# Will this change to a Trainium2 kernel pass its check?

The kernel runs 3 model parts in a row (gptneo, yuan, nllbd) on the 8 cores of one Trainium2 chip. It is written with Tile and Bass and kept as a source tree under src/, which a build step joins into one file. The check builds it, runs it in the instruction-level simulator with the race detector on, and compares the outputs with a reference. The source before the change passes.

## The change

~~~diff
--- a/src/schedule.py
+++ b/src/schedule.py
@@ -49,18 +49,23 @@
             turned.append(keys.turn_chunk(k, c, landed[c], free))
         warm.run(k, WARM_BANK, 48)
         tiles, root = y_norm.run(k)
-        qk, v, projected = project.run(k, tiles, root)
+        q = rope.rotated(k, 0, project.scaled(k, "q", project.product(k, "q", tiles), root))
         turned.append(keys.turn_chunk(k, AHEAD, landed[AHEAD], free))
-        qt, new = rope.run(k, qk)
-        k.pool.wait(projected)
-        memory.clear(k)
+        qt = rope.turned(k, q)
+        key = rope.rotated(k, 2, project.scaled(k, "k", project.product(k, "k", tiles), root))
+        new = rope.new_scores(k, key)
         emptied, kept = [], []
         for c in range(CHUNKS):
             if len(turned) < CHUNKS:
                 turned.append(keys.turn_chunk(k, len(turned), landed[len(turned)], free))
             scored = scores.chunk(k, c, turned[c][0], qt, emptied, kept)
         landed = [y_loads.cache(k, "v", c, (turned[c][1],)) for c in range(CHUNKS)]
-        normed, diag = soften.rows(k, kept[-1], new)
+        s = soften.folded(k, kept[-1])
+        projected = project.product(k, "v", tiles, emptied)
+        normed, diag = soften.rows(k, s, new)
+        v = project.scaled(k, "v", projected, root)
+        k.pool.wait(projected)
+        memory.clear(k)
         weights = soften.columns(k, normed)
         values.begin(k, v, diag)
         for c in range(CHUNKS):
--- a/src/yuan/config.py
+++ b/src/yuan/config.py
@@ -10,7 +10,7 @@
 SCALE = 0.088388348
 KEY_BANKS = (0, 1, 2, 3)
 TURN_BANKS = (6, 7)
-QK_BANK, V_BANK, Q_BANK = 4, 5, 6
+PROJECT_BANKS, Q_BANK = {"q": 4, "k": 6, "v": 5}, 7
 SCORE_BANKS = (4, 5)
 FOLD_BANK, BACK_BANKS = 6, (7, 4)
 MIX_BANKS = (0, 1)
--- a/src/yuan/project.py
+++ b/src/yuan/project.py
@@ -1,18 +1,17 @@
-from src.common.kinds import FN, OP
-from src.yuan.config import QK_BANK, TILES, V_BANK
-def run(k, tiles, root):
-    nc, pe, act, dve = k.nc, k.pe, k.act, k.dve
-    h, w = k.sb("y_h"), [k.sb("y_w" + n) for n in "qkv"]
-    out = [k.bank(QK_BANK)[:, 0:256], k.bank(QK_BANK)[:, 256:512], k.bank(V_BANK)[:, 0:256]]
+from src.common.kinds import FN
+from src.yuan.config import PROJECT_BANKS, TILES
+def product(k, name, tiles, after=()):
+    out = k.bank(PROJECT_BANKS[name])[:, 0:256]
+    k.pe.wait(*after)
     for t in range(TILES):
-        pe.wait(tiles[t])
-        for i in range(3):
-            m = nc.tensor.matmul(out=out[i], lhsT=h[:, t, :], rhs=w[i][:, t, :], start=t == 0 and i != 1, stop=t == TILES - 1, skip_group_check=True)
-    done, r = pe.mark(m), k.sb("y_stat")[:, 2:3]
-    k.ends(done, "y_wq", "y_wk", "y_wv")
-    act.wait(done, root)
-    qk = act.mark(nc.scalar.activation(out=k.sb("y_qk")[:].rearrange("p a b c -> p (a b c)"), in_=k.bank(QK_BANK), func=FN.Copy, scale=r))
-    dve.wait(done, root)
-    v = dve.mark(nc.vector.tensor_scalar(out=k.sb("y_vnew")[:].rearrange("p a b -> p (a b)"), in0=out[2], scalar1=r, scalar2=None, op0=OP.mult))
-    return qk, v, done
+        k.pe.wait(tiles[t])
+        m = k.nc.tensor.matmul(out=out, lhsT=k.sb("y_h")[:, t, :], rhs=k.sb("y_w" + name)[:, t, :], start=t == 0, stop=t == TILES - 1)
+    p = k.pe.mark(m)
+    k.ends(p, "y_w" + name)
+    return p
+def scaled(k, name, ready, root):
+    dest = {"q": k.sb("y_qk")[:, 0:2], "k": k.sb("y_qk")[:, 2:4], "v": k.sb("y_vnew")}[name]
+    dest = dest[:].rearrange("p a b -> p (a b)") if name == "v" else dest.rearrange("p a b c -> p (a b c)")
+    k.act.wait(ready, root)
+    return k.act.mark(k.nc.scalar.activation(out=dest, in_=k.bank(PROJECT_BANKS[name])[:, 0:256], func=FN.Copy, scale=k.sb("y_stat")[:, 2:3]))
 
--- a/src/yuan/rope.py
+++ b/src/yuan/rope.py
@@ -1,24 +1,28 @@
 from src.common import turn
 from src.common.kinds import OP
 from src.yuan.config import Q_BANK, SCALE
-def run(k, ready):
-    nc, dve = k.nc, k.dve
-    qk, t1, t2, rot, stat, angle = (k.sb(n) for n in ("y_qk", "y_t1", "y_t2", "y_rot", "y_stat", "turn"))
-    cos, sin = (angle[:, a:a + 64].unsqueeze(1).unsqueeze(1).broadcast_to([128, 4, 2, 64]) for a in (0, 64))
+def rotated(k, at, ready):
+    nc, dve, heads = k.nc, k.dve, slice(at, at + 2)
+    x, t1, t2, rot, angle = (k.sb(n) for n in ("y_qk", "y_t1", "y_t2", "y_rot", "turn"))
+    cos, sin = (angle[:, a:a + 64].unsqueeze(1).unsqueeze(1).broadcast_to([128, 2, 2, 64]) for a in (0, 64))
     dve.wait(ready)
-    dve.mark(nc.vector.tensor_tensor(out=t1[:], in0=qk[:], in1=cos, op=OP.mult))
-    dve.wait(dve.mark(nc.vector.tensor_tensor(out=t2[:], in0=qk[:], in1=sin, op=OP.mult)))
-    dve.mark(nc.vector.tensor_tensor(out=rot[:, :, 0, :], in0=t1[:, :, 0, :], in1=t2[:, :, 1, :], op=OP.subtract))
-    turned = dve.mark(nc.vector.tensor_tensor(out=rot[:, :, 1, :], in0=t1[:, :, 1, :], in1=t2[:, :, 0, :], op=OP.add))
-    k.pe.wait(turned)
-    q = turn.blocks(k, Q_BANK, [rot[:, i].rearrange("p a b -> p (a b)") for i in range(2)])
-    dve.wait(q)
-    pq = k.half(Q_BANK)[:, 0:256].rearrange("e (h t) -> e h t", h=2)
-    qt = dve.mark(nc.vector.tensor_copy(out=k.sb("y_qt")[:].rearrange("e t h -> e h t"), in_=pq))
+    dve.mark(nc.vector.tensor_tensor(out=t1[:, heads], in0=x[:, heads], in1=cos, op=OP.mult))
+    dve.wait(dve.mark(nc.vector.tensor_tensor(out=t2[:, heads], in0=x[:, heads], in1=sin, op=OP.mult)))
+    dve.mark(nc.vector.tensor_tensor(out=rot[:, heads, 0, :], in0=t1[:, heads, 0, :], in1=t2[:, heads, 1, :], op=OP.subtract))
+    return dve.mark(nc.vector.tensor_tensor(out=rot[:, heads, 1, :], in0=t1[:, heads, 1, :], in1=t2[:, heads, 0, :], op=OP.add))
+def turned(k, ready):
+    rot = k.sb("y_rot")
+    k.pe.wait(ready)
+    k.dve.wait(turn.blocks(k, Q_BANK, [rot[:, i].rearrange("p a b -> p (a b)") for i in range(2)]))
+    source = k.half(Q_BANK)[:, 0:256].rearrange("e (h t) -> e h t", h=2)
+    return k.dve.mark(k.nc.vector.tensor_copy(out=k.sb("y_qt")[:].rearrange("e t h -> e h t"), in_=source))
+def new_scores(k, ready):
+    nc, dve, rot, stat = k.nc, k.dve, k.sb("y_rot"), k.sb("y_stat")
+    dve.wait(ready)
     for i in range(2):
-        new = dve.mark(nc.vector.scalar_tensor_tensor(
-            out=t1[:, 0:1].rearrange("p a b c -> p (a b c)"), in0=rot[:, i].rearrange("p a b -> p (a b)"), scalar=-SCALE,
+        p = dve.mark(nc.vector.scalar_tensor_tensor(
+            out=k.sb("y_t1")[:, 0:1].rearrange("p a b c -> p (a b c)"), in0=rot[:, i].rearrange("p a b -> p (a b)"), scalar=-SCALE,
             in1=rot[:, 2 + i].rearrange("p a b -> p (a b)"), op0=OP.mult, op1=OP.mult, accum_out=stat[:, 4 + i:5 + i]))
-        dve.wait(new)
-    return qt, new
+        dve.wait(p)
+    return p
 
--- a/src/yuan/soften.py
+++ b/src/yuan/soften.py
@@ -1,18 +1,21 @@
-from src.common import turn, warm
+from src.common import turn
 from src.common.kinds import AX, FN, OP
 from src.yuan.config import BACK_BANKS, FOLD_BANK, GROUPS, PACK, RUN, SCALE, SPAN
-def rows(k, kept, new):
-    nc, pe, act, dve = k.nc, k.pe, k.act, k.dve
-    s = k.bank(FOLD_BANK)[:, 0:256].rearrange("p (a h s) -> p a h s", a=RUN, h=2)
+def scores(k):
+    return k.bank(FOLD_BANK)[:, 0:256].rearrange("p (a h s) -> p a h s", a=RUN, h=2)
+def folded(k, kept):
+    s = scores(k)
+    k.pe.wait(kept)
+    for a in range(RUN):
+        for n in ("y_high", "y_low"):
+            m = k.nc.tensor.matmul(out=s[:, a].rearrange("p h s -> p (h s)"), lhsT=k.sb(n)[:, a].rearrange("p n b -> p (n b)"), rhs=k.sb("fold")[:],
+                                   start=a == 0 and n == "y_high", stop=a == RUN - 1 and n == "y_low", skip_group_check=True)
+    return k.pe.mark(m)
+def rows(k, ready, new):
+    nc, act, dve, s = k.nc, k.act, k.dve, scores(k)
     e, pn, dg, stat = k.sb("y_pe"), k.sb("y_pn"), k.sb("y_dg"), k.sb("y_stat")
     fresh, top, low, gap, total = (stat[:, a:a + 2] for a in (4, 6, 8, 10, 12))
-    pe.wait(kept)
-    for a in range(RUN):
-        for n in ("y_high", "y_low"):
-            m = nc.tensor.matmul(out=s[:, a].rearrange("p h s -> p (h s)"), lhsT=k.sb(n)[:, a].rearrange("p n b -> p (n b)"), rhs=k.sb("fold")[:],
-                                 start=a == 0 and n == "y_high", stop=a == RUN - 1 and n == "y_low", skip_group_check=True)
-    dve.wait(pe.mark(m), new)
-    warm.run(k, BACK_BANKS[0], 12)
+    dve.wait(ready, new)
     dve.wait(dve.mark(nc.vector.tensor_reduce(out=top, in_=s.rearrange("p a h s -> p h a s"), axis=AX.XY, op=OP.max)))
     p = dve.mark(nc.vector.scalar_tensor_tensor(out=low, in0=top, scalar=-SCALE, in1=fresh, op0=OP.mult, op1=OP.min))
     dve.wait(p)
~~~

## Review

The diff reorders src/schedule.py around rope, project, soften and memory.clear, and moves banks in src/yuan/config.py. Which statements stand before and after the changed hunk in src/schedule.py, and which modules do they call for the banks, the pool engine and the tile memory?

~~~text
$ cat -n src/schedule.py | sed -n '1,80p'
1	from src.common import consts, vectors, warm
2	from src.common.exchange import Exchange
3	from src.common.kernel import Kernel
4	from src.gptneo import down, loads as g_loads, norm as g_norm, plan as g_plan, reduce, up
5	from src.gptneo.config import TURN_BANKS
6	from src.nllbd.config import CQ_BANK, UP_BANKS, WARM_BANK
7	from src.nllbd import claim, cross, finish, loads as n_loads, memory, mlp, plan as n_plan, residual, rows, self_in, self_mix
8	from src.yuan import keys, loads as y_loads, norm as y_norm, out, plan as y_plan, project, rope, scores, soften, values
9	from src.yuan.config import AHEAD, CHUNKS, EARLY
10	def shards(cols, rows, vec):
11	    heads = (None, cols[1], None, None)
12	    return {**g_loads.shards(cols, rows, vec), **y_loads.shards(cols, heads), **n_loads.shards(cols, rows, vec)}
13	def run(tc, ins, outs, stack):
14	    k = Kernel(tc, ins, outs, stack)
15	    nc = tc.nc
16	    consts.place(k.arena)
17	    vectors.place(k.arena)
18	    g_plan.place(k.arena)
19	    y_plan.place(k.arena)
20	    n_plan.place(k.arena)
21	    x = Exchange(k, stack, ["parts0", "y0", "mix", "y1", "mixa", "mixc", "parts1", "y2"], 8)
22	    with k.stage("gptneo"):
23	        landed = g_loads.inputs(k)
24	        ups, downs = g_loads.weights(k)
25	        small = vectors.load_early(k)
26	        ident = consts.make(k)
27	        late = vectors.load_late(k)
28	        k.table("exp")
29	        spread = vectors.spread_early(k, small, ident, TURN_BANKS[1])
30	        h = g_norm.run(k, landed, spread, ident)
31	        k.table("gelu")
32	        hid, up_read = up.run(k, h, ups)
33	        key_loads = [y_loads.cache(k, "k", c, (up_read,)) for c in range(AHEAD)]
34	        y_loads.weights(k)
35	        k.table("exp")
36	        vectors.spread_late(k, late, TURN_BANKS[0])
37	        down.run(k, hid, downs)
38	    x.swap_rows(k.arena.peek("parts0")[:], k.arena.peek("g_part")[:])
39	    free, turned = {}, []
40	    with k.stage("yuan_keys"):
41	        landed = key_loads + [y_loads.cache(k, "k", c, ()) for c in range(AHEAD, CHUNKS)]
42	        for c in range(EARLY):
43	            turned.append(keys.turn_chunk(k, c, landed[c], free))
44	    with k.stage("gptneo_sum"):
45	        reduce.run(k)
46	    x.gather_rows(k.arena.peek("y0")[:], k.arena.peek("g_ys")[:])
47	    with k.stage("yuan"):
48	        for c in range(EARLY, AHEAD):
49	            turned.append(keys.turn_chunk(k, c, landed[c], free))
50	        warm.run(k, WARM_BANK, 48)
51	        tiles, root = y_norm.run(k)
52	        qk, v, projected = project.run(k, tiles, root)
53	        turned.append(keys.turn_chunk(k, AHEAD, landed[AHEAD], free))
54	        qt, new = rope.run(k, qk)
55	        k.pool.wait(projected)
56	        memory.clear(k)
57	        emptied, kept = [], []
58	        for c in range(CHUNKS):
59	            if len(turned) < CHUNKS:
60	                turned.append(keys.turn_chunk(k, len(turned), landed[len(turned)], free))
61	            scored = scores.chunk(k, c, turned[c][0], qt, emptied, kept)
62	        landed = [y_loads.cache(k, "v", c, (turned[c][1],)) for c in range(CHUNKS)]
63	        normed, diag = soften.rows(k, kept[-1], new)
64	        weights = soften.columns(k, normed)
65	        values.begin(k, v, diag)
66	        for c in range(CHUNKS):
67	            mixed = values.chunk(k, c, landed[c], weights)
68	            if c % values.HALF == values.HALF - 1:
69	                values.finish(k, c // values.HALF, mixed)
70	        y_loads.out_weights(k, mixed)
71	        n_loads.memory(k, (projected, scored, kept[-1]))
72	        warm.run(k, WARM_BANK, 44)
73	    x.gather(k.arena.peek("mix")[:], k.arena.peek("y_mt")[:].rearrange("e h t -> e (h t)"))
74	    with k.stage("yuan_out"):
75	        claim.run(k)
76	        out.run(k)
77	        memory_turned = memory.turned(k)
78	        residual.begin(k)
79	        memory.projected(k, memory_turned)
80	    x.gather(k.arena.peek("y1")[:], k.arena.peek("y_ys")[:])
~~~

Inside the hunk stand y_norm.run, keys.turn_chunk, scores.chunk and values.begin, and after it n_loads.memory; line 19 places yuan's tiles through y_plan, imported on line 8 from src.yuan. Now that product v runs after the scores, y_h, y_wv, y_t1, y_rot and y_stat live differently: where does src/yuan/plan.py place them, and which tiles share their bytes?

~~~text
$ cat -n src/yuan/plan.py | sed -n '1,60p'
1	from src.common.kinds import BF, F32
2	from src.yuan.config import BLOCKS, CHUNKS, GROUPS, PACK, RUN, SPAN
3	KB = 1024
4	def place(arena):
5	    arena.plan("flow", 0, *((f"y_kv{c}", [128, BLOCKS, 128], BF) for c in range(CHUNKS)))
6	    arena.plan("keys", 0, ("y_kt", [128, CHUNKS * BLOCKS, 128], BF))
7	    arena.plan("keys", 44 * KB, ("y_pn", [128, RUN, PACK, 2, SPAN], BF))
8	    arena.plan("near", 0, *((f"y_w{n}", [128, 16, 256], BF) for n in "qkvo"))
9	    arena.plan("near", 16 * KB, ("y_blk", [128, PACK, 2, RUN, GROUPS], BF))
10	    arena.plan("work", 0, ("y_h", [128, 16, 128], BF), ("y_qk", [128, 4, 2, 64], F32), ("y_t1", [128, 4, 2, 64], F32), ("y_t2", [128, 4, 2, 64], F32),
11	               ("y_rot", [128, 4, 2, 64], BF), ("y_qt", [128, 128, 2], BF), ("y_dg", [128, 2, 128], BF), ("y_pe", [128, RUN, 2, SPAN], F32),
12	               ("y_mt", [128, 2, 128], BF), ("y_vnew", [128, 2, 128], BF), ("y_ys", [128, 256], BF))
13	    arena.plan("work", 0, ("y_high", [128, RUN, GROUPS, PACK], BF), ("y_low", [128, RUN, GROUPS, PACK], BF))
14	    arena.plan("near", 0, ("y_own0", [128, BLOCKS, PACK, 2], F32), ("y_own1", [128, BLOCKS, PACK, 2], F32), ("y_sum", [128, BLOCKS, PACK], F32))
15	    arena.plan("work", 6 * KB, ("y_sq1", [128, 1024], BF), ("y_sq2", [128, 1024], BF))
16	    arena.plan("fixed", 7 * KB - 64, ("y_stat", [128, 16], F32))
17	    arena.plan("mail", 8 * KB, ("mix", [128, 8, 256], BF), ("y1", [128, 8, 256], BF))
~~~

Lines 10 and 13 of src/yuan/plan.py start y_h and y_high both at offset 0 of work; lines 8, 9 and 14 set the y_w tiles, y_blk and y_own0 in near. Product v would read y_h and y_wv after the scores. Open hazards: those overlaps, banks 4 to 7, stale waits. Which lines of src/yuan/scores.py, called on schedule line 61, write y_high, y_low, y_blk, y_own0 and emptied?

~~~text
$ cat -n src/yuan/scores.py | sed -n '1,60p'
1	from src.common.kinds import OP
2	from src.yuan.config import BLOCKS, CHUNKS, PACK, PER_CHUNK, RUN, SCORE_BANKS
3	def chunk(k, c, keys, queries, emptied, kept):
4	    nc, dve, pool, kt, qt = k.nc, k.dve, k.pool, k.sb("y_kt"), k.sb("y_qt")
5	    out = k.bank(SCORE_BANKS[c % 2])[:, 0:BLOCKS * RUN].rearrange("p (n q) -> p n q", q=RUN)
6	    k.pe.wait(queries, *keys, *emptied[c - 2:c - 1] if c > 1 else ())
7	    for j in range(BLOCKS):
8	        group = c * PER_CHUNK + j // RUN
9	        m = nc.tensor.matmul(out=out[:, j, :], lhsT=kt[:, c * BLOCKS + j, :], rhs=qt[:, group * PACK:group * PACK + PACK, :].rearrange("e b h -> e (b h)"),
10	                             start=j == 0, stop=j == BLOCKS - 1, skip_group_check=True)
11	    p = k.pe.mark(m)
12	    own = k.sb(f"y_own{c % 2}")
13	    dve.wait(p, *kept[c - 2:c - 1] if c > 1 else ())
14	    mine = k.sb("blocks")[:].unsqueeze(1).broadcast_to([128, BLOCKS, RUN])
15	    emptied.append(dve.mark(nc.vector.tensor_tensor(out=own[:].rearrange("p n b h -> p n (b h)"), in0=out, in1=mine, op=OP.mult)))
16	    lane, engine = (dve, nc.vector) if c == CHUNKS - 1 else (pool, nc.gpsimd)
17	    score = k.sb("y_sum")
18	    lane.wait(emptied[-1], *kept[-1:])
19	    lane.wait(lane.mark(engine.tensor_tensor(out=score[:], in0=own[:, :, :, 0], in1=own[:, :, :, 1], op=OP.add)))
20	    score = score[:].rearrange("p (n a) b -> p n a b", a=RUN)
21	    high, low = (k.sb(n)[:, :, c * PER_CHUNK:c * PER_CHUNK + PER_CHUNK, :].rearrange("p a n b -> p n a b") for n in ("y_high", "y_low"))
22	    lane.wait(lane.mark(engine.tensor_copy(out=high, in_=score)))
23	    kept.append(lane.mark(engine.tensor_tensor(out=low, in0=score, in1=high, op=OP.subtract)))
24	    return p
~~~

Lines 10 and 13 of src/yuan/plan.py start y_h and y_high both at offset 0 of work, while the diff moves the read of y_h for product v behind the scores. Which lines of src/ define arena.plan, arena.peek, k.sb and k.ends, so that it can be read how offsets become addresses and tile lifetimes?

~~~text
$ grep -rnE 'def (plan|peek|sb|ends|bank|half|stage|wait|mark|place)\b' src
src/gptneo/plan.py:2:def place(arena):
src/nllbd/plan.py:3:def place(arena):
src/common/arena.py:21:    def plan(self, region, at, *rows):
src/common/arena.py:30:    def peek(self, name):
src/common/lane.py:12:    def mark(self, instruction):
src/common/lane.py:16:    def wait(self, *points):
src/common/consts.py:5:def place(arena):
src/common/vectors.py:8:def place(arena):
src/common/kernel.py:21:    def ends(self, point, *names):
src/common/kernel.py:32:    def stage(self, name):
src/build.py:181:    def place(name):
src/yuan/values.py:4:def bank(k, half):
src/yuan/plan.py:4:def place(arena):
~~~

Scores lines 14 to 23 write y_own, y_sum, y_high and y_low on dve or pool, the low half last, and emptied is a dve point; y_blk is not written there. The definition grep pointed to src/common/kernel.py 21 and 32. How do k.sb, k.ends and k.stage open and close a tile such as y_h or y_high, and how are overlapping tiles ordered?

~~~text
$ cat -n src/common/kernel.py | sed -n '1,80p'
1	from contextlib import contextmanager
2	from src.common.arena import Arena
3	from src.common.banks import Banks
4	from src.common.lane import Lane
5	from src.common.stream import Stream
6	class Kernel:
7	    def __init__(self, tc, ins, outs, stack):
8	        nc = tc.nc
9	        self.tc, self.nc, self.ins, self.outs = tc, nc, ins, outs
10	        self.arena, self.banks = Arena(nc, stack), Banks(nc)
11	        self.sb, self.bank, self.half = self.arena.__getitem__, self.banks.floats, self.banks.halves
12	        self.pe, self.act = Lane(tc, "pe", nc.tensor), Lane(tc, "act", nc.scalar)
13	        self.dve, self.pool = Lane(tc, "dve", nc.vector), Lane(tc, "pool", nc.gpsimd)
14	        self.sp = Lane(tc, "sp", nc.sync)
15	        self.lanes = [self.pe, self.act, self.dve, self.pool, self.sp]
16	        self.section, self.done = 0, None
17	        self.stream = Stream(self)
18	        self.tables = {"exp": "natural_log_exp_and_others", "gelu": "gelu_apprx_tanh_and_others"}
19	    def lists(self, point, *tensors):
20	        self.done.setdefault((point.sem, point.value), []).extend(t[:] for t in tensors)
21	    def ends(self, point, *names):
22	        self.named.update(names)
23	        self.lists(point, *(self.arena.peek(n) for n in names))
24	    def set_apart(self):
25	        if (self.dve.sem, self.dve.count) in self.done:
26	            self.dve.mark(self.nc.vector.memset(self.sb("pad")[:, 0:1], 0.0))
27	        if (self.act.sem, self.act.count) in self.done:
28	            self.act.mark(self.nc.scalar.copy(out=self.sb("pad")[:, 1:2], in_=self.sb("eps")[:, 0:1]))
29	    def table(self, which):
30	        self.nc.scalar.preload_act_table_set(self.tables[which])
31	    @contextmanager
32	    def stage(self, name):
33	        self.section += 1
34	        self.done, self.named = {}, set()
35	        for lane in self.lanes:
36	            lane.restart(self.section)
37	        self.stream.restart()
38	        self.arena.used.clear()
39	        self.banks.used.clear()
40	        with self.tc.tile_critical(name=name, done=self.done):
41	            yield
42	            self.set_apart()
43	            last = [(lane.sem, lane.count) for lane in self.lanes if lane.count]
44	            used = [self.arena.peek(n) for n in sorted(self.arena.used - self.named)] + [self.banks.banks[i] for i in sorted(self.banks.used)]
45	            for key in last:
46	                self.done.setdefault(key, []).extend(t[:] for t in used)
~~~

src/common/kernel.py lines 40 to 46 show yields inside one tile_critical per stage, with the tensors listed at points; nothing there orders y_h against y_high inside a stage. The grep pointed to src/common/arena.py 21 and 30. Does plan give every row list its own start at region plus offset, so that y_h and y_high on work 0 really share bytes, and how large are the regions?

~~~text
$ cat -n src/common/arena.py | sed -n '1,60p'
1	from concourse import mybir
2	from src.common.kinds import BF, F32
3	KB = 1024
4	REGIONS = {
5	    "flow": 64 * KB,
6	    "keys": 64 * KB,
7	    "near": 32 * KB,
8	    "mail": 24 * KB,
9	    "work": 16 * KB,
10	    "fixed": 7 * KB,
11	}
12	WIDTH = {BF: 2, F32: 4}
13	class Arena:
14	    def __init__(self, nc, stack):
15	        hold = stack.enter_context(nc.sbuf_tensor("arena", [128, sum(REGIONS.values())], mybir.dt.uint8))
16	        self.nc, self.start, self.tensors, self.used = nc, {}, {}, set()
17	        at = nc.lookup_mloc(hold).addr
18	        assert at % 32 == 0
19	        for region, size in REGIONS.items():
20	            self.start[region], at = at, at + size
21	    def plan(self, region, at, *rows):
22	        for name, shape, dtype in rows:
23	            size = WIDTH[dtype]
24	            for n in shape[1:]:
25	                size *= n
26	            size = -(-size // 32) * 32
27	            assert at + size <= REGIONS[region], f"{name} ends at {at + size} of {region}"
28	            self.tensors[name] = self.nc.alloc_sbuf_tensor_at(name, shape, dtype, offset=self.start[region] + at)
29	            at += size
30	    def peek(self, name):
31	        return self.tensors[name]
32	    def __getitem__(self, name):
33	        self.used.add(name)
34	        return self.tensors[name]
~~~

src/common/arena.py lines 21 to 29 give each plan call its own start, so y_h and y_high share bytes from work offset 0. The diff also puts product k in bank 6, listed in TURN_BANKS, waiting on tiles alone. Which engine empties the banks in keys.turn_chunk, and what does free make PE wait on?

~~~text
$ grep -rnE . src/yuan/keys.py
1:from src.common import evac, turn
2:from src.yuan.config import BLOCKS, EARLY, KEY_BANKS
3:EMPTIES = "DADAD"
4:PER_BANK = 8
5:def turn_chunk(k, c, landed, free):
6:    kv, kt = k.sb(f"y_kv{c}"), k.sb("y_kt")
7:    k.pe.wait(landed)
8:    points = []
9:    for j in range(BLOCKS // PER_BANK):
10:        bank = KEY_BANKS[j % len(KEY_BANKS)]
11:        k.pe.wait(free.get(bank))
12:        read = turn.blocks(k, bank, [kv[:, j * PER_BANK + i, :] for i in range(PER_BANK)])
13:        lane = k.dve if EMPTIES[(c * len(KEY_BANKS) + j) % 5] == "D" else k.act
14:        at = c * BLOCKS + j * PER_BANK
15:        free[bank] = evac.copy(k, lane, kt[:, at:at + PER_BANK, :].rearrange("p b s -> p (b s)"), k.half(bank), read)
16:        points.append(free[bank])
17:        if c == EARLY and j == 0:
18:            k.ends(read, "y_kt")
19:    k.ends(read, f"y_kv{c}")
20:    return points, read
~~~

src/yuan/keys.py lines 10 to 16 turn the keys in KEY_BANKS, 0 to 3 by the diff's context, so bank 6 is not taken by turn_chunk. Still unknown are the other takers of banks 4 to 7 in yuan and the sizes behind y_high and y_own0. Which lines of src/yuan name a bank or define RUN, GROUPS, PACK, BLOCKS and SPAN?

~~~text
$ grep -rnE 'BANK|k\.bank|k\.half|WARM|warm\.|^(CHUNKS|BLOCKS|PACK|RUN|GROUPS|SPAN|AHEAD|EARLY|PER_CHUNK|TILES|[A-Z_, ]+) = ' src/yuan
src/yuan/norm.py:5:from src.yuan.config import TILES, TURN_BANKS
src/yuan/norm.py:9:    low = turn.blocks(k, TURN_BANKS[0], [x[:, t::TILES] for t in range(8)])
src/yuan/norm.py:10:    high = turn.blocks(k, TURN_BANKS[1], [x[:, t::TILES] for t in range(8, 16)])
src/yuan/norm.py:18:    tiles = turn.scaled_dve(k, TURN_BANKS[0], h, g[:, 0:8], None, low) + turn.scaled_act(k, TURN_BANKS[1], h[:, 8:16, :], g[:, 8:16], None, high)
src/yuan/config.py:1:TILES = 16
src/yuan/config.py:2:CHUNKS = 8
src/yuan/config.py:3:RUN = 8
src/yuan/config.py:4:PACK = RUN // 2
src/yuan/config.py:5:SPAN = 128 // RUN
src/yuan/config.py:6:GROUPS = 128 // PACK
src/yuan/config.py:7:PER_CHUNK = GROUPS // CHUNKS
src/yuan/config.py:8:BLOCKS = PER_CHUNK * RUN
src/yuan/config.py:9:EARLY, AHEAD = 2, 4
src/yuan/config.py:10:SCALE = 0.088388348
src/yuan/config.py:11:KEY_BANKS = (0, 1, 2, 3)
src/yuan/config.py:12:TURN_BANKS = (6, 7)
src/yuan/config.py:13:QK_BANK, V_BANK, Q_BANK = 4, 5, 6
src/yuan/config.py:14:SCORE_BANKS = (4, 5)
src/yuan/config.py:15:FOLD_BANK, BACK_BANKS = 6, (7, 4)
src/yuan/config.py:16:MIX_BANKS = (0, 1)
src/yuan/config.py:17:OUT_BANK = 2
src/yuan/values.py:2:from src.yuan.config import BLOCKS, CHUNKS, MIX_BANKS, PACK, PER_CHUNK, RUN
src/yuan/values.py:3:HALF = CHUNKS // 2
src/yuan/values.py:5:    return k.bank(MIX_BANKS[half])[:, 0:128].rearrange("e (t h) -> e t h", h=2)
src/yuan/project.py:2:from src.yuan.config import QK_BANK, TILES, V_BANK
src/yuan/project.py:6:    out = [k.bank(QK_BANK)[:, 0:256], k.bank(QK_BANK)[:, 256:512], k.bank(V_BANK)[:, 0:256]]
src/yuan/project.py:14:    qk = act.mark(nc.scalar.activation(out=k.sb("y_qk")[:].rearrange("p a b c -> p (a b c)"), in_=k.bank(QK_BANK), func=FN.Copy, scale=r))
src/yuan/rope.py:3:from src.yuan.config import Q_BANK, SCALE
src/yuan/rope.py:14:    q = turn.blocks(k, Q_BANK, [rot[:, i].rearrange("p a b -> p (a b)") for i in range(2)])
src/yuan/rope.py:16:    pq = k.half(Q_BANK)[:, 0:256].rearrange("e (h t) -> e h t", h=2)
src/yuan/plan.py:3:KB = 1024
src/yuan/soften.py:3:from src.yuan.config import BACK_BANKS, FOLD_BANK, GROUPS, PACK, RUN, SCALE, SPAN
src/yuan/soften.py:6:    s = k.bank(FOLD_BANK)[:, 0:256].rearrange("p (a h s) -> p a h s", a=RUN, h=2)
src/yuan/soften.py:15:    warm.run(k, BACK_BANKS[0], 12)
src/yuan/soften.py:39:    back = [turn.blocks(k, BACK_BANKS[a // 8], blocks[a:a + 8]) for a in range(0, RUN, 8)]
src/yuan/soften.py:44:                source = k.half(BACK_BANKS[j]).rearrange("p (a n b) -> p b a n", a=8, b=PACK)[:, :, :, g]
src/yuan/scores.py:2:from src.yuan.config import BLOCKS, CHUNKS, PACK, PER_CHUNK, RUN, SCORE_BANKS
src/yuan/scores.py:5:    out = k.bank(SCORE_BANKS[c % 2])[:, 0:BLOCKS * RUN].rearrange("p (n q) -> p n q", q=RUN)
src/yuan/out.py:2:from src.yuan.config import OUT_BANK
src/yuan/out.py:4:    nc, mix, wo, out = k.nc, k.sb("mix"), k.sb("y_wo"), k.bank(OUT_BANK)[:, 0:256]
(49 lines in all)
~~~

src/yuan/config.py lines 3 to 8 give RUN 8, PACK 4, GROUPS 32, so y_high is 8*32*4*2 = 2048 bytes and y_low the same: together exactly the 16*128*2 = 4096 bytes of y_h. Bank 5 is covered by emptied. Which lines of src/ name y_h, y_high, y_low, y_blk or y_wv, to show whether anything rewrites y_h and who shares y_wv?

~~~text
$ grep -rnE '"y_(h|high|low|blk|wv|w|vnew)"|y_w\{|def clear|def product' src
src/nllbd/memory.py:12:def clear(k):
src/yuan/norm.py:8:    x, h, stat = k.sb("y0"), k.sb("y_h"), k.sb("y_stat")
src/yuan/values.py:10:            k.nc.tensor.matmul(out=bank(k, half)[:, :, i], lhsT=k.sb("y_vnew")[:, i, :], rhs=k.sb("y_dg")[:, i, half * 64:half * 64 + 64],
src/yuan/values.py:13:    v, blk, out = k.sb(f"y_kv{c}"), k.sb("y_blk"), bank(k, c // HALF)
src/yuan/project.py:5:    h, w = k.sb("y_h"), [k.sb("y_w" + n) for n in "qkv"]
src/yuan/project.py:12:    k.ends(done, "y_wq", "y_wk", "y_wv")
src/yuan/project.py:16:    v = dve.mark(nc.vector.tensor_scalar(out=k.sb("y_vnew")[:].rearrange("p a b -> p (a b)"), in0=out[2], scalar1=r, scalar2=None, op0=OP.mult))
src/yuan/plan.py:8:    arena.plan("near", 0, *((f"y_w{n}", [128, 16, 256], BF) for n in "qkvo"))
src/yuan/plan.py:9:    arena.plan("near", 16 * KB, ("y_blk", [128, PACK, 2, RUN, GROUPS], BF))
src/yuan/plan.py:10:    arena.plan("work", 0, ("y_h", [128, 16, 128], BF), ("y_qk", [128, 4, 2, 64], F32), ("y_t1", [128, 4, 2, 64], F32), ("y_t2", [128, 4, 2, 64], F32),
src/yuan/plan.py:12:               ("y_mt", [128, 2, 128], BF), ("y_vnew", [128, 2, 128], BF), ("y_ys", [128, 256], BF))
src/yuan/plan.py:13:    arena.plan("work", 0, ("y_high", [128, RUN, GROUPS, PACK], BF), ("y_low", [128, RUN, GROUPS, PACK], BF))
src/yuan/soften.py:11:        for n in ("y_high", "y_low"):
src/yuan/soften.py:13:                                 start=a == 0 and n == "y_high", stop=a == RUN - 1 and n == "y_low", skip_group_check=True)
src/yuan/soften.py:35:    nc, dve, pn, blk, half = k.nc, k.dve, k.sb("y_pn"), k.sb("y_blk"), GROUPS // 2
src/yuan/scores.py:21:    high, low = (k.sb(n)[:, :, c * PER_CHUNK:c * PER_CHUNK + PER_CHUNK, :].rearrange("p a n b -> p n a b") for n in ("y_high", "y_low"))
src/yuan/loads.py:5:    return [k.stream.load("y_w" + n, k.ins["yuan_w_" + n].rearrange("(p k) n -> p (k n)", k=TILES), lambda t: t[:].rearrange("p k n -> p (k n)"), run=1024) for n in "qkv"]
~~~

In that list src/yuan/norm.py line 8 takes y_h before project, and scores line 21 takes y_high and y_low; y_blk on y_wv's bytes is taken in soften line 35 and values line 13. Still open are memory.clear, which moves behind product v, and the bytes it writes. What does src/nllbd/memory.py, found at line 12 by the grep, write and on which engine?

~~~text
$ cat -n src/nllbd/memory.py | sed -n '1,40p'
1	from src.common import evac, turn
2	from src.common.vectors import bias
3	from src.common.kinds import FN, OP
4	from src.nllbd.config import CK_BANK, CV_BANK, MEM_BANKS, MEM_TILES, TILES
5	def turned(k):
6	    mem, memt, points = k.sb("n_mem"), k.sb("n_memt"), []
7	    for a in range(MEM_TILES):
8	        p = turn.blocks(k, MEM_BANKS[a], [mem[:, a, t::TILES] for t in range(TILES)])
9	        lane = k.act if a == 1 else k.dve
10	        points.append(evac.copy(k, lane, memt[:, :, a * 128:a * 128 + 128], k.half(MEM_BANKS[a]).rearrange("p (t r) -> p t r", t=TILES), p))
11	    return points
12	def clear(k):
13	    for n in ("n_ck", "n_cv", "n_kp", "n_vp"):
14	        p = k.pool.mark(k.nc.gpsimd.memset(k.sb(n)[:], 0.0))
15	    return p
16	def projected(k, ready):
17	    nc, memt = k.nc, k.sb("n_memt")
18	    k.pe.wait(*ready)
19	    out = k.bank(CK_BANK)[:, 0:384]
20	    for t in range(TILES):
21	        m = nc.tensor.matmul(out=out, lhsT=k.sb("n_wck")[:, t, :], rhs=memt[:, t, :], start=t == 0, stop=t == TILES - 1)
22	    p = k.pe.mark(m)
23	    ck, b = k.sb("n_ck"), bias(k, "nllbd_b_ck")
24	    k.dve.wait(p)
25	    k.dve.mark(nc.vector.tensor_scalar(out=ck[0:64, 0, :], in0=out[0:64], scalar1=b[0:64], scalar2=None, op0=OP.add))
26	    k.act.wait(p)
27	    k.act.mark(nc.scalar.activation(out=ck[64:128, 1, :], in_=out[64:128], func=FN.Identity, bias=b[64:128], scale=1.0))
28	    out = k.bank(CV_BANK)[:, 0:384].rearrange("p (a f) -> p a f", a=MEM_TILES)
29	    for a in range(MEM_TILES):
30	        for t in range(TILES):
31	            m = nc.tensor.matmul(out=out[:, a, :], lhsT=memt[:, t, a * 128:a * 128 + 128], rhs=k.sb("n_wcv")[:, t, :],
32	                                 start=a == t == 0, stop=t == TILES - 1, skip_group_check=True)
33	    k.dve.wait(k.pe.mark(m))
34	    for i in range(2):
35	        own = slice(i * 64, i * 64 + 64)
36	        k.dve.mark(nc.vector.tensor_copy(out=k.sb("n_cv")[:, :, i, own], in_=out[:, :, own]))
~~~

memory.clear, lines 12 to 15, fills n_ck, n_cv, n_kp and n_vp with zeros on the gpsimd engine; in the changed order this follows the wait on product v and may overlap soften in time. Which regions and offsets do these four tiles take in src/nllbd/plan.py, and do they lie on y_pn, y_blk, y_pe or the cache tiles?

~~~text
$ grep -rnE 'plan\(|n_ck|n_cv|n_kp|n_vp' src/nllbd/plan.py
4:    arena.plan("keys", 0, *((f"n_w{n}", [128, 8, 128], BF) for n in ("q", "k", "v", "cq", "ck", "cv")), ("n_wo", [128, 8, 1024], BF),
6:    arena.plan("near", 0, ("n_mem", [128, 3, 1024], BF), ("n_memt", [128, 8, 384], BF), ("n_ck", [128, 2, 384], BF), ("n_cv", [128, 3, 2, 128], BF),
7:               ("n_kp", [128, 2, 128], BF), ("n_vp", [128, 2, 128], BF))
8:    arena.plan("flow", 0, ("n_xn", [128, 1024], BF), ("n_h", [128, 8, 128], BF), ("n_q", [128, 128], BF), ("n_e", [128, 2, 384], F32), ("n_p", [128, 2, 384], BF),
11:    arena.plan("mail", 16 * KB, ("mixa", [128, 8, 128], BF), ("mixc", [128, 8, 128], BF), ("parts1", [128, 8, 128], BF), ("y2", [128, 8, 128], BF))
~~~

Lines 6 and 7 of src/nllbd/plan.py put n_ck at 6144 + 6144 = 12288 and end n_vp at 16384 of near, inside y_wk (8192 to 16384) and clear of y_blk; that hazard closes. Left is how the stale read of y_h shows itself. Does lib/concourse have a check on reads of memory whose bytes another tensor wrote last?

~~~text
$ grep -rnE '(uninit|stale|clobber|overwritten|last_writer|wrong tensor|another tensor|different tensor|owner)' lib/concourse
(library or docs, not printed)
~~~

The search names an option check_uninitialized_reads in lib/concourse/timeline_sim.py but does not say what it compares, so it does not settle how the fault is reported. The overlap of y_h with y_high and y_low is settled by lines read. Does the check report it as a bad read, or as a mismatch of outputs?

## Verdict

1. The change moves product v behind the scores and the fold, and gives q, k and v banks 4, 6 and 5.
2. Before, src/yuan/project.py read y_h for q, k and v before scores.chunk ran, so the reuse of its bytes was safe.
3. src/yuan/plan.py lines 10 and 13 both start at work offset 0, and src/common/arena.py lines 21 to 29 give each plan call its own start. y_h is 16*128*2 = 4096 bytes; y_high and y_low are 8*32*4*2 = 2048 each, together the same 4096.
4. src/yuan/scores.py lines 20 to 23 fill both tiles over the 8 chunks. folded makes PE wait for kept[-1], and product v follows on PE. The accesses are ordered, so no race should be seen, but lhsT y_h now holds the score halves.
5. Bank 5 is guarded by emptied. In bank 6, product q waits on every entry of tiles before k starts; the fold follows kept[-1] on dve, which runs after new_scores waited for k. keys.turn_chunk uses KEY_BANKS 0 to 3.
6. memory.clear fills near 12288 to 16384, inside y_wk, already read. y_own and y_sum end at 2560, inside y_wq; y_wv stays intact until y_blk.
7. The overlap weighs most and fires: v is computed from another tensor's bytes. Open: the simulator might report it as mismatched outputs instead.

Forecast: bad read.

## The check

~~~text
tile_stack_gptneo_yuan_nllbd.py: 48 modules, 1126 lines
E   concourse.bass_interp.WorkerFailure: Worker process crashed during simulation: 1 (exit code 1), 2 (exit code 1), 3 (exit code 1), 4 (exit code 1), 5 (exit code 1), 6 (exit code 1), 7 (exit code 1), 8 (exit code 1)
E   Worker 1 raised RuntimeError: Attempt to read data for sbuf tensor timed_kernel/y_h_143 (id: 54) accessed memory that's potentially conflicting with
E     - timed_kernel/y_high_154 (debug: Some(OpDebugInfo(OpDebugInfoData { op_name: None, tensorizer_id: None, filename: Some("tile_stack_gptneo_yuan_nllbd.py"), lineno: Some(60), bass_funcname: Some("common_arena__Arena.plan"), kernel_name: Some("test_tile_stack_gptneo_yuan_nllbd:timed_kernel"), 
E    [len(self.mem_ids) = 110]
E   caused by RuntimeError: in instruction I-1532: OpDebugInfo(OpDebugInfoData { op_name: None, tensorizer_id: None, filename: Some("tile_stack_gptneo_yuan_nllbd.py"), lineno: Some(853), bass_funcname: Some("yuan_project__product"), kernel_name: Some("test_tile_stack_gptneo_yuan_nllbd:timed_kernel"), 
E   (The other workers' errors are in this exception's `raised`, and on stderr.)
1 failed
~~~

## Finding the cause

The check answered the open point: bad read was right, the message naming y_h with y_high as conflicting in project.product. A remedy is to give y_high and y_low other bytes. Left open before is y_blk on y_wv's bytes. Does src/yuan/soften.py, as changed, write y_blk after product v, and which engine reads y_high and y_low last?

~~~text
$ cat -n src/yuan/soften.py | sed -n '1,55p'
1	from src.common import turn
2	from src.common.kinds import AX, FN, OP
3	from src.yuan.config import BACK_BANKS, FOLD_BANK, GROUPS, PACK, RUN, SCALE, SPAN
4	def scores(k):
5	    return k.bank(FOLD_BANK)[:, 0:256].rearrange("p (a h s) -> p a h s", a=RUN, h=2)
6	def folded(k, kept):
7	    s = scores(k)
8	    k.pe.wait(kept)
9	    for a in range(RUN):
10	        for n in ("y_high", "y_low"):
11	            m = k.nc.tensor.matmul(out=s[:, a].rearrange("p h s -> p (h s)"), lhsT=k.sb(n)[:, a].rearrange("p n b -> p (n b)"), rhs=k.sb("fold")[:],
12	                                   start=a == 0 and n == "y_high", stop=a == RUN - 1 and n == "y_low", skip_group_check=True)
13	    return k.pe.mark(m)
14	def rows(k, ready, new):
15	    nc, act, dve, s = k.nc, k.act, k.dve, scores(k)
16	    e, pn, dg, stat = k.sb("y_pe"), k.sb("y_pn"), k.sb("y_dg"), k.sb("y_stat")
17	    fresh, top, low, gap, total = (stat[:, a:a + 2] for a in (4, 6, 8, 10, 12))
18	    dve.wait(ready, new)
19	    dve.wait(dve.mark(nc.vector.tensor_reduce(out=top, in_=s.rearrange("p a h s -> p h a s"), axis=AX.XY, op=OP.max)))
20	    p = dve.mark(nc.vector.scalar_tensor_tensor(out=low, in0=top, scalar=-SCALE, in1=fresh, op0=OP.mult, op1=OP.min))
21	    dve.wait(p)
22	    g = dve.mark(nc.vector.tensor_tensor(out=gap, in0=low, in1=fresh, op=OP.subtract))
23	    act.wait(p)
24	    for i in range(2):
25	        act.mark(nc.scalar.activation(out=e[:, :, i, :], in_=s[:, :, i, :], func=FN.Exp, bias=low[:, i:i + 1], scale=SCALE, accum_out=total[:, i:i + 1]))
26	    act.wait(g)
27	    dve.wait(act.mark(nc.scalar.activation(out=gap, in_=gap, func=FN.Exp)))
28	    dve.wait(dve.mark(nc.vector.tensor_tensor(out=total, in0=total, in1=gap, op=OP.add)))
29	    dve.wait(dve.mark(nc.vector.reciprocal(out=total, in_=total)))
30	    for i in range(2):
31	        each = e[:, :, i, :].unsqueeze(2).broadcast_to([128, RUN, PACK, SPAN])
32	        p = dve.mark(nc.vector.tensor_scalar(out=pn[:, :, :, i, :], in0=each, scalar1=total[:, i:i + 1], scalar2=None, op0=OP.mult))
33	    dve.wait(dve.mark(nc.vector.tensor_tensor(out=gap, in0=gap, in1=total, op=OP.mult)))
34	    for i in range(2):
35	        d = dve.mark(nc.vector.tensor_scalar(out=dg[:, i, :], in0=k.sb("ident")[:], scalar1=gap[:, i:i + 1], scalar2=None, op0=OP.mult))
36	    return p, d
37	def columns(k, ready):
38	    nc, dve, pn, blk, half = k.nc, k.dve, k.sb("y_pn"), k.sb("y_blk"), GROUPS // 2
39	    k.pe.wait(ready)
40	    blocks = [pn[:, a].rearrange("p b h s -> p (b h s)") for a in range(RUN)]
41	    points = []
42	    back = [turn.blocks(k, BACK_BANKS[a // 8], blocks[a:a + 8]) for a in range(0, RUN, 8)]
43	    for g in (slice(0, half), slice(half, GROUPS)):
44	        for i in range(2):
45	            for j, p in enumerate(back):
46	                dve.wait(p)
47	                source = k.half(BACK_BANKS[j]).rearrange("p (a n b) -> p b a n", a=8, b=PACK)[:, :, :, g]
48	                own = k.sb("blocks")[:].rearrange("p (b h) -> p b h", h=2)[:, :, i].unsqueeze(2).unsqueeze(3).broadcast_to([128, PACK, 8, half])
49	                done = dve.mark(nc.vector.tensor_tensor(out=blk[:, :, i, 8 * j:8 * j + 8, g], in0=source, in1=own, op=OP.mult))
50	        points.append(done)
51	    return points
~~~

soften lines 39 to 49 write y_blk on dve after back, transposes that PE runs after product v in its order, so that hazard closes; folded line 11 reads y_high and y_low on PE. Bytes inside y_wq, 2560 to 6656 of near, are the candidate place. Who else takes near there, and when is it loaded?

~~~text
$ grep -rnE '"near"|"n_mem|"n_memt|def memory|y_own|"y_sum"' src
src/nllbd/plan.py:6:    arena.plan("near", 0, ("n_mem", [128, 3, 1024], BF), ("n_memt", [128, 8, 384], BF), ("n_ck", [128, 2, 384], BF), ("n_cv", [128, 3, 2, 128], BF),
src/nllbd/memory.py:6:    mem, memt, points = k.sb("n_mem"), k.sb("n_memt"), []
src/nllbd/memory.py:17:    nc, memt = k.nc, k.sb("n_memt")
src/nllbd/loads.py:13:def memory(k, after):
src/nllbd/loads.py:15:    _whole(k, "n_mem", "mem", MEM_TILES)
src/common/arena.py:7:    "near": 32 * KB,
src/yuan/plan.py:8:    arena.plan("near", 0, *((f"y_w{n}", [128, 16, 256], BF) for n in "qkvo"))
src/yuan/plan.py:9:    arena.plan("near", 16 * KB, ("y_blk", [128, PACK, 2, RUN, GROUPS], BF))
src/yuan/plan.py:14:    arena.plan("near", 0, ("y_own0", [128, BLOCKS, PACK, 2], F32), ("y_own1", [128, BLOCKS, PACK, 2], F32), ("y_sum", [128, BLOCKS, PACK], F32))
src/yuan/scores.py:12:    own = k.sb(f"y_own{c % 2}")
src/yuan/scores.py:17:    score = k.sb("y_sum")
~~~

n_loads.memory, schedule line 71 before the change, loads memory within the yuan stage behind projected, scored and kept[-1]. Which tile does src/nllbd/loads.py fill there, and does its wait take those points before its first byte?

~~~text
$ cat -n src/nllbd/loads.py | sed -n '1,50p'
1	from src.nllbd.config import HIDDEN, MEM_TILES, TILES
2	def shards(cols, rows, vec):
3	    out = {"nllbd_w_" + n: cols for n in ("q", "k", "v", "cq", "ck", "cv", "up")}
4	    out.update({"nllbd_b_" + n: vec for n in ("q", "k", "v", "cq", "ck", "cv", "up", "down")})
5	    return {**out, "nllbd_w_down": rows}
6	def _tiled(k, names, after=()):
7	    return [k.stream.load("n_w" + n, k.ins["nllbd_w_" + n].rearrange("(p k) n -> p k n", k=TILES), after=after) for n in names]
8	def _line(k, name, v):
9	    return k.stream.load(name, k.ins["nllbd_b_" + v].rearrange("(a n) -> a n", a=1))
10	def _whole(k, name, v, n):
11	    w = k.ins["nllbd_" + v].rearrange("(k p) n -> p k n", p=128)
12	    return [k.stream.load(name, w[:, t, :], lambda x: x[:, t, :]) for t in range(n)]
13	def memory(k, after):
14	    k.sp.wait(*after)
15	    _whole(k, "n_mem", "mem", MEM_TILES)
16	    _tiled(k, ("ck", "cv"))
17	def self_weights(k, after):
18	    qkv = _tiled(k, ("q", "k", "v"), after)
19	    line = _line(k, "n_bo", "o")
20	    _whole(k, "n_wo", "w_o", TILES)
21	    return qkv, line
22	def cross_weights(k, after):
23	    q, = _tiled(k, ("cq",), after)
24	    line = _line(k, "n_bco", "co")
25	    _whole(k, "n_wco", "w_co", TILES)
26	    return q, line
27	def mlp_weights(k, after):
28	    up = k.stream.load("n_up", k.ins["nllbd_w_up"].rearrange("(p k) n -> p k n", k=TILES), after=after)
29	    return up, _whole(k, "n_down", "w_down", HIDDEN)
~~~

How does src/common/stream.py, imported by src/common/kernel.py line 5, make a load wait for the points it is given?

~~~text
$ cat -n src/common/stream.py | sed -n '1,60p'
1	from src.common.lane import Point
2	RING = 12
3	class Stream:
4	    def __init__(self, k):
5	        self.k = k
6	        self.sems = [k.tc.alloc_semaphore(f"load{i}") for i in range(RING)]
7	        self.groups = {}
8	        self.turn = 0
9	        self.restart()
10	    def restart(self):
11	        self.counts = [0] * RING
12	    def load(self, name, source, part=None, after=(), run=None):
13	        k, slot = self.k, self.turn % RING
14	        self.turn += 1
15	        sem = self.sems[slot]
16	        if self.counts[slot]:
17	            k.sp.wait(Point(sem, self.counts[slot], k.section))
18	        k.sp.wait(*after)
19	        tensor = k.arena.peek(name)
20	        k.nc.sync.dma_start(out=part(tensor) if part else tensor[:], in_=source, max_dma_last_dim=run).then_inc(sem, 16)
21	        self.counts[slot] += 16
22	        point = Point(sem, self.counts[slot], k.section)
23	        k.lists(point, tensor)
24	        return point
25	    def group(self, label, engine, loads):
26	        k, tensors = self.k, {}
27	        sem = self.groups[label] = k.tc.alloc_semaphore(label)
28	        for name, part, source in loads:
29	            t = tensors.setdefault(name, k.arena.peek(name))
30	            engine.dma_start(out=part(t), in_=source).then_inc(sem, 16)
31	        point = Point(sem, 16 * len(loads), k.section)
32	        k.lists(point, *tensors.values())
33	        return point
~~~

src/nllbd/loads.py line 14 makes sp wait for projected, scored and kept[-1] before n_mem is loaded, and src/common/stream.py issues it from sync. n_mem takes 0 to 6144 of near; product v now follows the fold on PE, so projected covers the last read of y_high and y_low. Does the kernel pass with both tiles placed after y_sum in near?

The message names a read of y_h in project.product that finds bytes last written through y_high. src/yuan/plan.py lines 10 and 13 put y_h and y_high both at work offset 0; y_high and y_low, 2048 bytes each, cover the 4096 bytes of y_h. src/yuan/scores.py lines 20 to 23 write them for every chunk, and folded makes PE wait for kept[-1] before the v product runs. The change's schedule line project.product(k, "v", tiles, emptied) stands after scores and fold, so the tile is already lost. Old bytes were safe because q, k and v were multiplied first. In near, bytes 2560 to 6656 lie in y_wq, whose read by product q precedes the scores on PE; n_mem waits for projected, which now follows the fold.

~~~diff
--- a/src/yuan/plan.py
+++ b/src/yuan/plan.py
@@ -10,8 +10,8 @@
     arena.plan("work", 0, ("y_h", [128, 16, 128], BF), ("y_qk", [128, 4, 2, 64], F32), ("y_t1", [128, 4, 2, 64], F32), ("y_t2", [128, 4, 2, 64], F32),
                ("y_rot", [128, 4, 2, 64], BF), ("y_qt", [128, 128, 2], BF), ("y_dg", [128, 2, 128], BF), ("y_pe", [128, RUN, 2, SPAN], F32),
                ("y_mt", [128, 2, 128], BF), ("y_vnew", [128, 2, 128], BF), ("y_ys", [128, 256], BF))
-    arena.plan("work", 0, ("y_high", [128, RUN, GROUPS, PACK], BF), ("y_low", [128, RUN, GROUPS, PACK], BF))
-    arena.plan("near", 0, ("y_own0", [128, BLOCKS, PACK, 2], F32), ("y_own1", [128, BLOCKS, PACK, 2], F32), ("y_sum", [128, BLOCKS, PACK], F32))
+    arena.plan("near", 0, ("y_own0", [128, BLOCKS, PACK, 2], F32), ("y_own1", [128, BLOCKS, PACK, 2], F32), ("y_sum", [128, BLOCKS, PACK], F32),
+               ("y_high", [128, RUN, GROUPS, PACK], BF), ("y_low", [128, RUN, GROUPS, PACK], BF))
     arena.plan("work", 6 * KB, ("y_sq1", [128, 1024], BF), ("y_sq2", [128, 1024], BF))
     arena.plan("fixed", 7 * KB - 64, ("y_stat", [128, 16], F32))
     arena.plan("mail", 8 * KB, ("mix", [128, 8, 256], BF), ("y1", [128, 8, 256], BF))
~~~

The kernel likely passes: y_h and y_wv keep their bytes until product v, y_high and y_low lie on the spent y_wq, and the load of n_mem waits for projected behind the fold. What remains open is an order in the yuan_out stage for bytes 6144 to 6656, likely covered by the stage's end.

~~~text
tile_stack_gptneo_yuan_nllbd.py: 48 modules, 1126 lines
Relative error of output 0 in the simulator: 2.825e-03
Relative error of output 1 in the simulator: 4.173e-03
Relative error of output 2 in the simulator: 6.447e-03
1 passed
~~~

## Why

In src/yuan/plan.py, y_h and the pair y_high and y_low both started at work offset 0, and the pair's 2 × 2048 bytes per partition covered all 4096 of y_h. The change moved product v behind the scores and the fold. By then src/yuan/scores.py lines 20 to 23 had written the pair, and folded had made PE wait for kept[-1], so the read of y_h came after those writes. The run stopped in project.product on that read, naming y_high as conflicting. With the pair placed after y_sum in near and the new order kept, the run passed.

In these runs, y_h served product v where v was multiplied before the scores wrote the shared bytes, or where the score halves lay on other bytes; v after the scores on shared bytes failed.

Read before the verdict: src/schedule.py:1-80, src/yuan/plan.py:1-60, src/yuan/scores.py:1-60, src/common/kernel.py:1-80, src/common/arena.py:1-60, src/nllbd/memory.py:1-40.
